# Will this change to a Trainium2 kernel pass its check?

The kernel runs 3 model parts in a row (persimmon, moonl, qwen317) on the 8 cores of one Trainium2 chip. It is written with Tile and Bass and kept as a source tree under src/, which a build step joins into one file. The check builds it, runs it in the instruction-level simulator with the race detector on, and compares the outputs with a reference. The source before the change passes.

## The change

~~~diff
--- a/src/common/exchange.py
+++ b/src/common/exchange.py
@@ -3,10 +3,9 @@
 from concourse.replica_groups import get_cc_xor_peer_info
 CORES = 8
 ALL = [list(range(CORES))]
-def engines(mask, i):
+def engines(mask):
     able = [1 << e for e in range(16) if mask >> e & 1]
-    at = 2 * i % len(able)
-    return able[at] | able[at + 1]
+    return sum(able[:8])
 class Exchange:
     def __init__(self, job):
         self.job, self.call, self.used = job, None, 0
@@ -26,7 +25,7 @@
         self.send(dst, src, repeat="R p k i -> S p R k i")
     def stack_rows(self, dst, src):
         self.send(dst, src, repeat="R p n -> S (R p) n")
-    def to_first(self, pages, before=0):
+    def to_first(self, pages):
         sem = self.call.sems[self.used]
         self.used += 1
         for arm in self.job.tc.SwitchCoreId([mybir.EngineType.Pool], n=128):
@@ -34,13 +33,12 @@
             first = arm.logical - rank
             if rank:
                 peer = get_cc_xor_peer_info(arm.logical, rank)
-                for i, (page, rows) in enumerate(pages):
-                    mask = engines(peer.peer_dma_mask, before + i)
-                    to = dict(pid=peer.peer_pid, routing_id=peer.peer_routing_id, dma_engine_mask=mask)
+                for page, rows in pages:
+                    to = dict(pid=peer.peer_pid, routing_id=peer.peer_routing_id, dma_engine_mask=engines(peer.peer_dma_mask))
                     self.call.remote_dma(page[16 * rank : 16 * rank + 16, :], rows, remote_sem=sem, **to)
             else:
                 masks = [get_cc_xor_peer_info(first + r, r).peer_dma_mask for r in range(1, CORES)]
-                count = sum(engines(m, before + i).bit_count() for m in masks for i in range(len(pages)))
+                count = sum(engines(m).bit_count() for m in masks) * len(pages)
                 self.call.wait_inc(sem, count, acquire=[page[:] for page, _ in pages])
     def store_own(self, out, pages, tiles):
         for t, (_, rows) in zip(tiles, pages):
--- a/src/ending.py
+++ b/src/ending.py
@@ -33,6 +33,7 @@
         begun = gate_up.blocks(0, range(0, 1))
         qwen317_plan.load_weights(job, [begun])
         moonl_plan.load_down(job, [begun])
+        qwen317_plan.load_output(job, [begun])
         gate_up.blocks(0, range(1, 3))
         summed = middle.sum_columns(job, 2, m.banks[6])
         gated = gate_up.blocks(0, range(3, HIDDEN_BLOCKS))
@@ -49,10 +50,10 @@
     x.gather(m.group2[:], own[:])
     down(4, 0, 1)
     with job.section():
-        gate_up.blocks(2, range(1))
+        read = gate_up.blocks(2, range(2))
+        qwen317_plan.load_values(job, [read])
         enter.columns(job, m.recv5, m.banks[6])
-        read = gate_up.blocks(2, range(1, 2))
-        qwen317_plan.load_values(job, [read])
+        gate_up.blocks(2, range(2, 3))
         job.act.preload_act_table_set("natural_log_exp_and_others")
         enter.measure(job, m.banks[7])
         project.project(job, m.banks[5])
@@ -60,11 +61,9 @@
     for sent in early:
         x.gather(*sent)
     with job.section():
-        gate_up.blocks(2, range(2, 3))
         attend.turn(job, flip_bank)
         gated = gate_up.blocks(2, range(3, HIDDEN_BLOCKS))
         job.result([m.group2], [gated])
-        qwen317_plan.load_output(job, [gated])
         finish.clear(job, [gated])
         job.act.preload_act_table_set("natural_log_exp_and_others")
         scored = attend.scores(job, m.banks[5])
--- a/src/handover.py
+++ b/src/handover.py
@@ -34,13 +34,13 @@
     with job.section():
         copies, _ = mlp.down(job, 5, out, banks, (), range(1))
         ready = enter.latent(job, 0, own, normed, m.banks[6])
-        copies += mlp.down(job, 5, out, banks, (), range(1, 2))[0]
+        copies += mlp.down(job, 5, out, banks, (), range(1, 3))[0]
         lat = enter.flip_latent(job, 0, ready, m.banks[7])
         job.touch(out)
     x.gather(m.latent0[:], lat[:])
     with job.section():
         squared = turn_entry(job, 1, m.banks[4])
-        rest, lowered = mlp.down(job, 5, out, banks, (), range(2, 4))
+        rest, lowered = mlp.down(job, 5, out, banks, (), range(3, 4))
         job.result([out], [*copies, *rest])
     x.scatter(m.recv5[:], out[:])
     with job.section():
@@ -50,14 +50,16 @@
         project.turn_tables(job, m.banks[4], [lowered])
         projection.arrange(0)
         ready = enter.latent(job, 1, own, normed, m.banks[6])
+        qwen317_plan.load_keys(job, range(2), [job.P.last()])
         asked = projection.queries(0)
         job.result([m.tokens0], [asked])
         lat = enter.flip_latent(job, 1, ready, m.banks[7])
     x.gather(m.latent1[:], lat[:])
     return projection
 def down_and_entry(job):
-    m, x, banks = job.mem, job.exchange, job.mem.ring(0, 1, 2, 3)
+    m, x, banks, pages = job.mem, job.exchange, job.mem.ring(0, 1, 2, 3), tail.pages(job)
     job.tail_marks, job.xT_marks, job.normed_mark, job.latn_read = [None, None], [None, None], None, None
+    job.kcache_marks = [None] * 4
     projection = second_half(job, banks, *first_half(job, banks))
     units = attention.begin(job, projection.marks)
     steps = units.tiles(ORDER, job.send_rows)
@@ -65,9 +67,8 @@
         projection.keys_values(0)
         advance(steps, 2)
         tail.rows_out(job, (5,), m.ring(4, 5, 7))
-    pages = tail.pages(job)
-    for i in range(0, 6, 2):
-        x.to_first(pages[i : i + 2], i)
+    for i in (0, 2, 4):
+        x.to_first(pages[i : i + 2])
     with job.section():
         advance(steps, 2)
         projection.banks, projection.swap_banks = m.ring(0, 1, 7), m.ring(4)
@@ -75,13 +76,10 @@
         asked = projection.queries(1)
         job.result([m.tokens1], [asked])
         full = projection.keys_values(1)
+        qwen317_plan.load_keys(job, range(2, 4), [full])
+        qwen317_plan.load_small(job, [asked])
     with job.tc.If(job.rank < 1):
         x.store_own(job.outs[0], pages, range(6))
-        x.store_others(job.outs[0], pages[:4], range(4))
-    with job.section():
-        qwen317_plan.load_small(job, [asked])
-        qwen317_plan.load_keys(job, [full])
-    with job.tc.If(job.rank < 1):
-        x.store_others(job.outs[0], pages[4:], range(4, 6))
+        x.store_others(job.outs[0], pages, range(6))
     return units, steps
 
--- a/src/moonl/plan.py
+++ b/src/moonl/plan.py
@@ -25,8 +25,8 @@
     put("latent1", (128, 8, 4, 32), BF16, 43008, (5, 7))
     put("v2", (128, 5, 256), BF16, 45056, (7, 8))
     put("krT", (128, 5, 128), BF16, 47616, (7, 8))
-    put("wq2", (128, 12, 384), BF16, 49152, (4, 7))
-    put("wkv", (128, 12, 448), BF16, 58368, (4, 7))
+    put("wkv", (128, 12, 448), BF16, 49152, (4, 7))
+    put("wq2", (128, 12, 384), BF16, 59904, (4, 7))
     put("wlift", (128, 3, 512), BF16, 69120, (4, 7))
     put("wgu", (128, 12, 1024), BF16, 73728, (5, 10))
     put("wo2", (128, 2, 1536), BF16, 98304, (5, 8))
--- a/src/qwen317/plan.py
+++ b/src/qwen317/plan.py
@@ -35,11 +35,12 @@
     put("twice3", (128, 32), BF16, 106144, (9, 11))
     put("y3", (128, 2048), BF16, 90112, (11, 11))
     put("y2", (16, 2048), BF16, 94208, (11, 11))
-def load_keys(job, after):
+def load_keys(job, parts, after):
     m = job.mem
     job.touch(m.kcache)
     src = job.ins["qwen317_k_past"].rearrange("b o (p j) e -> p (b o) (j e)", j=4)
-    job.kcache_marks = [job.stream.load(m.kcache[:, 4 * i : 4 * i + 4, :], src[:, 4 * i : 4 * i + 4], after) for i in range(4)]
+    for i in parts:
+        job.kcache_marks[i] = job.stream.load(m.kcache[:, 4 * i : 4 * i + 4, :], src[:, 4 * i : 4 * i + 4], after)
 def load_values(job, after):
     m = job.mem
     job.touch(m.vcache)
~~~

## Review

The change touches exchange.py, ending.py, handover.py and two plan files. In src/common/exchange.py, who increments and who waits on the semaphore of to_first, and how are semaphores and engine masks chosen?

~~~text
$ cat -n src/common/exchange.py | sed -n '1,50p'
1	from contextlib import contextmanager
2	from concourse import mybir
3	from concourse.replica_groups import get_cc_xor_peer_info
4	CORES = 8
5	ALL = [list(range(CORES))]
6	def engines(mask, i):
7	    able = [1 << e for e in range(16) if mask >> e & 1]
8	    at = 2 * i % len(able)
9	    return able[at] | able[at + 1]
10	class Exchange:
11	    def __init__(self, job):
12	        self.job, self.call, self.used = job, None, 0
13	    @contextmanager
14	    def block(self, buffers, sends):
15	        with self.job.tc.collective(replica_groups=ALL, sems=sends, shared_outs=buffers) as self.call:
16	            self.used = 0
17	            yield
18	    def send(self, dst, src, **pattern):
19	        sem = self.call.sems[self.used]
20	        self.used += 1
21	        count = self.call.remote_dma_broadcast_einops(dst, src, remote_sem=sem, **pattern)
22	        self.call.wait_inc(sem, count, acquire=[dst])
23	    def scatter(self, dst, src):
24	        self.send(dst, src, rearrange="R (S i) n -> S (R i) n")
25	    def gather(self, dst, src):
26	        self.send(dst, src, repeat="R p k i -> S p R k i")
27	    def stack_rows(self, dst, src):
28	        self.send(dst, src, repeat="R p n -> S (R p) n")
29	    def to_first(self, pages, before=0):
30	        sem = self.call.sems[self.used]
31	        self.used += 1
32	        for arm in self.job.tc.SwitchCoreId([mybir.EngineType.Pool], n=128):
33	            rank = arm.logical % CORES
34	            first = arm.logical - rank
35	            if rank:
36	                peer = get_cc_xor_peer_info(arm.logical, rank)
37	                for i, (page, rows) in enumerate(pages):
38	                    mask = engines(peer.peer_dma_mask, before + i)
39	                    to = dict(pid=peer.peer_pid, routing_id=peer.peer_routing_id, dma_engine_mask=mask)
40	                    self.call.remote_dma(page[16 * rank : 16 * rank + 16, :], rows, remote_sem=sem, **to)
41	            else:
42	                masks = [get_cc_xor_peer_info(first + r, r).peer_dma_mask for r in range(1, CORES)]
43	                count = sum(engines(m, before + i).bit_count() for m in masks for i in range(len(pages)))
44	                self.call.wait_inc(sem, count, acquire=[page[:] for page, _ in pages])
45	    def store_own(self, out, pages, tiles):
46	        for t, (_, rows) in zip(tiles, pages):
47	            self.job.sp.dma_start(out[128 * t : 128 * t + 16, :], rows)
48	    def store_others(self, out, pages, tiles):
49	        for t, (page, _) in zip(tiles, pages):
50	            self.job.sp.dma_start(out[128 * t + 16 : 128 * t + 128, :], page[16:, :])
~~~

Lines 29 to 44 of src/common/exchange.py show one semaphore per to_first and a receiver count summed per page from the same mask function. In src/handover.py, in which order do the sections place latent gathers, page sends and stores in the old code?

~~~text
$ cat -n src/handover.py | sed -n '1,80p'
1	from src.common.attend import advance
2	from src.moonl import attention, enter, project
3	from src.moonl.config import HALVES, ORDER
4	from src.persimmon import mlp, tail
5	from src.qwen317 import plan as qwen317_plan
6	def turn_entry(job, half, bank):
7	    marks = tail.rows_out(job, HALVES[half], job.mem.ring(6, 7))
8	    job.tail_marks[half] = marks[-1:]
9	    return enter.square(job, half, enter.columns(job, half, marks, bank), bank, "moonl_g_a")
10	def first_half(job, banks):
11	    m, x = job.mem, job.exchange
12	    for t in range(5):
13	        out = job.send_rows()
14	        with job.section():
15	            if t == 3:
16	                project.widen_angles(job)
17	                attention.silence_copy(job)
18	            wait = job.up_ready, *job.wdn_marks
19	            if t == 4:
20	                copies, _ = mlp.down(job, t, out, banks, wait, range(2))
21	                squared = turn_entry(job, 0, m.banks[4])
22	                copies += mlp.down(job, t, out, banks, wait, range(2, 4))[0]
23	            else:
24	                copies, _ = mlp.down(job, t, out, banks, wait)
25	            job.result([out], copies)
26	        x.scatter(getattr(m, f"recv{t}")[:], out[:])
27	    with job.section():
28	        own, normed = enter.norm(job, 0, squared, m.banks[5])
29	    x.gather(m.tokens0[:], own[:])
30	    return own, normed
31	def second_half(job, banks, own, normed):
32	    m, x, out = job.mem, job.exchange, job.send_rows()
33	    projection = project.Projection(job)
34	    with job.section():
35	        copies, _ = mlp.down(job, 5, out, banks, (), range(1))
36	        ready = enter.latent(job, 0, own, normed, m.banks[6])
37	        copies += mlp.down(job, 5, out, banks, (), range(1, 2))[0]
38	        lat = enter.flip_latent(job, 0, ready, m.banks[7])
39	        job.touch(out)
40	    x.gather(m.latent0[:], lat[:])
41	    with job.section():
42	        squared = turn_entry(job, 1, m.banks[4])
43	        rest, lowered = mlp.down(job, 5, out, banks, (), range(2, 4))
44	        job.result([out], [*copies, *rest])
45	    x.scatter(m.recv5[:], out[:])
46	    with job.section():
47	        own, normed = enter.norm(job, 1, squared, m.banks[5])
48	    x.gather(m.tokens1[:], own[:])
49	    with job.section():
50	        project.turn_tables(job, m.banks[4], [lowered])
51	        projection.arrange(0)
52	        ready = enter.latent(job, 1, own, normed, m.banks[6])
53	        asked = projection.queries(0)
54	        job.result([m.tokens0], [asked])
55	        lat = enter.flip_latent(job, 1, ready, m.banks[7])
56	    x.gather(m.latent1[:], lat[:])
57	    return projection
58	def down_and_entry(job):
59	    m, x, banks = job.mem, job.exchange, job.mem.ring(0, 1, 2, 3)
60	    job.tail_marks, job.xT_marks, job.normed_mark, job.latn_read = [None, None], [None, None], None, None
61	    projection = second_half(job, banks, *first_half(job, banks))
62	    units = attention.begin(job, projection.marks)
63	    steps = units.tiles(ORDER, job.send_rows)
64	    with job.section():
65	        projection.keys_values(0)
66	        advance(steps, 2)
67	        tail.rows_out(job, (5,), m.ring(4, 5, 7))
68	    pages = tail.pages(job)
69	    for i in range(0, 6, 2):
70	        x.to_first(pages[i : i + 2], i)
71	    with job.section():
72	        advance(steps, 2)
73	        projection.banks, projection.swap_banks = m.ring(0, 1, 7), m.ring(4)
74	        projection.arrange(1)
75	        asked = projection.queries(1)
76	        job.result([m.tokens1], [asked])
77	        full = projection.keys_values(1)
78	    with job.tc.If(job.rank < 1):
79	        x.store_own(job.outs[0], pages, range(6))
80	        x.store_others(job.outs[0], pages[:4], range(4))
~~~

The order of sections in src/handover.py is printed through line 80, with asked at line 53 before latent1. In src/qwen317/plan.py, at which offsets and phases do kcache, vcache and the output weights lie, and what do their loads wait for?

~~~text
$ cat -n src/qwen317/plan.py | sed -n '1,71p'
1	import numpy as np
2	from src.common.arena import BF16, F32
3	EIGHT = ("core_a", "core_b", "hbm")
4	SHARDS = {
5	    **{f"qwen317_w_{n}": (None, EIGHT) for n in "qkv"},
6	    **{f"qwen317_{n}_past": (None, EIGHT, None, None) for n in "kv"},
7	    "qwen317_w_o": (EIGHT, None),
8	}
9	def place(mem):
10	    put = mem.place
11	    put("kcache", (128, 16, 512), BF16, 49152, (8, 11))
12	    put("wo3", (128, 2, 2048), BF16, 65536, (8, 11))
13	    put("wq3", (128, 16, 256), BF16, 106496, (9, 10))
14	    put("wkv3", (128, 2, 16, 128), BF16, 114688, (9, 10))
15	    put("vcache", (128, 16, 4, 128), BF16, 122880, (9, 11))
16	    put("heads3", (128, 2, 128), BF16, 73728, (11, 11))
17	    put("partials3", (128, 2048), BF16, 98304, (11, 11))
18	    put("gain3", (32, 2, 128), BF16, 206432, (8, 11))
19	    put("angles3", (32, 2, 64), BF16, 206944, (8, 11))
20	    put("turn3", (32, 2, 2, 128), F32, 207200, (8, 11))
21	    put("pick", (32, 2), F32, 209248, (8, 11))
22	    put("width_gain3", (128, 16), BF16, 210240, (8, 11))
23	    for i, name in enumerate(("x3T", "h3T", "squares3", "spread_q")):
24	        put(name, (128, 16, 32), BF16, 196608 + 1024 * i, (10, 11))
25	    for i, name in enumerate(("qk3", "turned3", "crossed3")):
26	        put(name, (32, 2, 128), F32, 200704 + 1024 * i, (10, 11))
27	    put("p3", (32, 512), BF16, 203776, (10, 11))
28	    put("junk3", (32, 128), F32, 104448, (10, 11))
29	    put("qkr3", (32, 2, 128), BF16, 104960, (10, 11))
30	    put("v3", (32, 128), BF16, 105472, (10, 11))
31	    put("pT3", (128, 128), BF16, 105728, (10, 11))
32	    put("new3", (32, 32), BF16, 105984, (10, 11))
33	    put("stats3", (32, 16), F32, 106048, (10, 11))
34	    put("ones3", (128, 2), BF16, 106112, (9, 11))
35	    put("twice3", (128, 32), BF16, 106144, (9, 11))
36	    put("y3", (128, 2048), BF16, 90112, (11, 11))
37	    put("y2", (16, 2048), BF16, 94208, (11, 11))
38	def load_keys(job, after):
39	    m = job.mem
40	    job.touch(m.kcache)
41	    src = job.ins["qwen317_k_past"].rearrange("b o (p j) e -> p (b o) (j e)", j=4)
42	    job.kcache_marks = [job.stream.load(m.kcache[:, 4 * i : 4 * i + 4, :], src[:, 4 * i : 4 * i + 4], after) for i in range(4)]
43	def load_values(job, after):
44	    m = job.mem
45	    job.touch(m.vcache)
46	    src = job.ins["qwen317_v_past"].rearrange("b o (p j) e -> p (b o) j e", j=4)
47	    job.vcache_marks = [job.stream.load(m.vcache[:, 4 * i : 4 * i + 4], src[:, 4 * i : 4 * i + 4], after) for i in range(4)]
48	def load_weights(job, after):
49	    m, load = job.mem, job.stream.load
50	    job.touch(m.wq3, m.wkv3)
51	    job.wqkv3_marks = []
52	    for n, dst in (("q", m.wq3[:]), ("k", m.wkv3[:, 0]), ("v", m.wkv3[:, 1])):
53	        w = job.ins[f"qwen317_w_{n}"].rearrange("(p k) c -> p k c", k=16)
54	        job.wqkv3_marks.append(load(dst, w, after))
55	def load_output(job, after):
56	    job.touch(job.mem.wo3)
57	    wo = job.ins["qwen317_w_o"].rearrange("(k p) c -> p k c", p=128)
58	    job.wo3_mark = job.stream.load(job.mem.wo3[:], wo, after)
59	def load_small(job, after):
60	    m, ins, load = job.mem, job.ins, job.stream.load
61	    job.touch(m.gain3, m.angles3, m.pick, m.width_gain3)
62	    job.small3_marks = [load(m.width_gain3[:], ins["qwen317_g_a"].rearrange("(p k) -> p k", k=16), after)]
63	    for j, n in enumerate(("g_qn", "g_kn")):
64	        g = ins[f"qwen317_{n}"].rearrange("(o c) -> o c", o=1).broadcast_to([32, 128])
65	        job.small3_marks.append(load(m.gain3[:, j, :], g, after))
66	    for j, n in enumerate(("cos", "sin")):
67	        job.small3_marks.append(load(m.angles3[:, j, :], ins[f"qwen317_{n}"].broadcast_to([32, 64]), after))
68	    table, rows = np.zeros((32, 2), np.float32), np.arange(32)
69	    table[rows, rows % 2] = 1.0
70	    pick = job.nc.inline_tensor(table, name="pick")
71	    job.small3_marks.append(load(m.pick[:], pick[:, :], after))
~~~

The loads call job.stream.load with a list of instructions to wait for. In src/common/stream.py, on which queue do the loads run, and how is each load ordered after the instructions in its list?

~~~text
$ cat -n src/common/stream.py | sed -n '1,21p'
1	from src.common.order import Mark, hold
2	class Stream:
3	    def __init__(self, job, depth):
4	        self.job, self.depth, self.count = job, depth, 0
5	        self.sems = [job.tc.alloc_semaphore(f"load{i}") for i in range(depth)]
6	    def load(self, dst, src, after=()):
7	        sp, lap, sem = self.job.sp, self.count // self.depth, self.sems[self.count % self.depth]
8	        if lap:
9	            sp.wait_ge(sem, 16 * lap)
10	        hold(sp, *after)
11	        sp.dma_start(dst, src).then_inc(sem, 16)
12	        self.count += 1
13	        return Mark(sem, 16 * lap + 16)
14	class Batch:
15	    def __init__(self, job, engine, name):
16	        self.engine, self.sem, self.count = engine, job.tc.alloc_semaphore(name), 0
17	    def load(self, dst, src):
18	        self.engine.dma_start(dst, src).then_inc(self.sem, 16)
19	        self.count += 1
20	    def landed(self):
21	        return Mark(self.sem, 16 * self.count)
~~~

The changed order of gate_up.blocks, load_values and load_output is in src/ending.py, of which nothing is printed outside the change. In which order do the sections of that file place gate_up.blocks, load_values and load_output in the old code?

~~~text
$ cat -n src/ending.py | sed -n '1,80p'
1	from src.common.warm import keep
2	from src.moonl import middle, mlp, tail
3	from src.moonl import plan as moonl_plan
4	from src.moonl.config import HIDDEN_BLOCKS, WIDTH
5	from src.qwen317 import attend, enter, finish, prepare, project
6	from src.qwen317 import plan as qwen317_plan
7	def fillers(job):
8	    job.key_marks = [None] * 8
9	    return [lambda bank, pair=pair: prepare.flip_keys(job, pair, bank) for pair in range(8)]
10	def run(job, attended, left):
11	    m, x = job.mem, job.exchange
12	    banks, flip_bank = m.ring(0, 1, 2, 3), m.banks[4]
13	    gate_up, rows = mlp.GateUp(job), tail.Rows(job)
14	    def down(*tiles):
15	        for t in tiles:
16	            out = job.send_rows()
17	            with job.section():
18	                copies, _ = mlp.down(job, t, out, banks, gate_up.ready, m.token_rows if t == 4 else None)
19	                job.result([out, m.token_rows] if t == 4 else [out], copies)
20	            if t == 4:
21	                x.stack_rows(m.recv5[:, :WIDTH], m.token_rows[112:128, :])
22	            x.scatter(getattr(m, f"recv{t}")[:, :WIDTH], out[:, :WIDTH])
23	    with job.section():
24	        summed = middle.sum_columns(job, 1, m.banks[6])
25	        copies = [fill(m.banks[i % 4]) for i, fill in enumerate(left)]
26	        rooted = middle.root(job, summed, m.banks[4])
27	        middle.token_residual(job, m.ring(5, 6, 7))
28	        own = middle.norm(job, rooted)
29	        for copy in copies:
30	            copy()
31	    x.gather(m.group1[:], own[:])
32	    with job.section():
33	        begun = gate_up.blocks(0, range(0, 1))
34	        qwen317_plan.load_weights(job, [begun])
35	        moonl_plan.load_down(job, [begun])
36	        gate_up.blocks(0, range(1, 3))
37	        summed = middle.sum_columns(job, 2, m.banks[6])
38	        gated = gate_up.blocks(0, range(3, HIDDEN_BLOCKS))
39	        job.result([m.group0], [gated])
40	        gate_up.blocks(1, range(2))
41	        job.act.preload_act_table_set("natural_log_exp_and_others")
42	        rooted = middle.root(job, summed, m.banks[7])
43	        gated = gate_up.blocks(1, range(2, HIDDEN_BLOCKS))
44	        job.result([m.group1], [gated])
45	        own = middle.norm(job, rooted)
46	        enter.selections(job)
47	        prepare.tables(job)
48	        prepare.clear(job, [job.V.last()])
49	    x.gather(m.group2[:], own[:])
50	    down(4, 0, 1)
51	    with job.section():
52	        gate_up.blocks(2, range(1))
53	        enter.columns(job, m.recv5, m.banks[6])
54	        read = gate_up.blocks(2, range(1, 2))
55	        qwen317_plan.load_values(job, [read])
56	        job.act.preload_act_table_set("natural_log_exp_and_others")
57	        enter.measure(job, m.banks[7])
58	        project.project(job, m.banks[5])
59	        early = [tail.columns_out(job, g, m.banks[6 + g]) for g in range(2)]
60	    for sent in early:
61	        x.gather(*sent)
62	    with job.section():
63	        gate_up.blocks(2, range(2, 3))
64	        attend.turn(job, flip_bank)
65	        gated = gate_up.blocks(2, range(3, HIDDEN_BLOCKS))
66	        job.result([m.group2], [gated])
67	        qwen317_plan.load_output(job, [gated])
68	        finish.clear(job, [gated])
69	        job.act.preload_act_table_set("natural_log_exp_and_others")
70	        scored = attend.scores(job, m.banks[5])
71	        softened = attend.soften(job, m.banks[5], scored)
72	        divided = attend.divide(job, softened)
73	    down(2)
74	    with job.section():
75	        attend.flip_weights(job, flip_bank, divided)
76	    down(3)
77	    with job.section():
78	        mixed = attend.values(job, m.banks[5])
79	        y3 = finish.product(job, mixed, banks)
80	    x.stack_rows(m.partials3[:], y3)
~~~

The plan lines place kcache at 49152 to 65536, so its first half lies on wkv under the change and its last part on wq2. In src/moonl/project.py, which instructions read wq2?

~~~text
$ cat -n src/moonl/project.py | sed -n '1,80p'
1	from concourse import mybir
2	from src.common.order import hold
3	from src.common.tables import swap
4	from src.moonl.config import BLOCKS, HALVES, HEADS, LATENT_BLOCKS, PLAIN, SCALE, TILES, TURNED
5	Op, Act = mybir.AluOpType, mybir.ActivationFunctionType
6	def widen_angles(job):
7	    m, pool = job.mem, job.pool
8	    job.touch(m.angles2, m.wide_angles)
9	    hold(pool, *job.angle2_marks)
10	    for j in range(2):
11	        for part in range(4):
12	            dst = m.wide_angles[:, j, :, 32 * part : 32 * part + 32]
13	            sign = -1.0 if j == 1 and part % 2 == 0 else 1.0
14	            job.widened = job.G.tick(pool.tensor_scalar(dst, m.angles2[:, j], sign, None, Op.mult))
15	def turn_tables(job, bank, after):
16	    m, pe, act = job.mem, job.pe, job.act
17	    job.touch(m.turn2_0, m.turn2_1, m.wide_angles, m.table16, bank.pair)
18	    for j, table in enumerate((m.turn2_0, m.turn2_1)):
19	        hold(pe, job.widened, bank.free)
20	        for t in range(TILES):
21	            last = pe.transpose(bank.b16[:, 128 * t : 128 * t + 128], m.wide_angles[:, j, t, :], job.ident)
22	        hold(act, job.P.tick(last), *after)
23	        src = bank.b16[:, : 128 * TILES].rearrange("p (t i) -> p t i", t=TILES)
24	        bank.free = job.turn2_ready = job.A.tick(act.activation(table[:], src, Act.Copy, scale=SCALE))
25	    job.touch(m.qrz)
26	    hold(job.pool, *after, job.G.last())
27	    for h in range(HEADS):
28	        other = slice(TURNED - TURNED * h, 2 * TURNED - TURNED * h)
29	        job.qr_cleared = job.G.tick(job.pool.memset(m.qrz[other, h], 0.0))
30	        hold(job.pool, job.qr_cleared)
31	class Projection:
32	    def __init__(self, job):
33	        m = job.mem
34	        self.job, self.banks, self.swap_banks = job, m.ring(0, 1, 2, 3), m.ring(4, 5)
35	        self.marks = {n: [None] * TILES for n in ("qn", "qr", "kn", "kr", "v")}
36	        self.turned = self.moved = None
37	    def columns(self, half, weights, blocks, source):
38	        job, pe, width = self.job, self.job.pe, 128 * len(HALVES[half])
39	        bank = self.banks.next()
40	        job.touch(bank.pair)
41	        hold(pe, bank.free)
42	        for k in range(blocks):
43	            last = pe.matmul(bank.f32[:, :width], weights(k), source(k), start=k == 0, stop=k == blocks - 1)
44	        return bank, job.P.tick(last)
45	    def note(self, name, half, mark):
46	        for t in HALVES[half]:
47	            self.marks[name][t] = mark
48	    def queries(self, half):
49	        job, m, pe, dve, act, V = self.job, self.job.mem, self.job.pe, self.job.dve, self.job.act, self.job.V
50	        tokens, tiles = getattr(m, f"tokens{half}"), HALVES[half]
51	        width, part = 128 * len(tiles), slice(tiles[0], tiles[-1] + 1)
52	        source = lambda k: tokens[:, :, k, :]
53	        by_core = lambda ap: ap.rearrange("p (r t i) -> p r t i", r=8, t=len(tiles))
54	        by_tile = lambda ap: ap.rearrange("p t (r i) -> p r t i", r=8)
55	        job.touch(m.wq2, m.qnT, m.qrz, m.table16, m.turn2_0, m.turn2_1, m.qraw, m.qt, m.qx)
56	        hold(pe, *job.wq2_marks)
57	        raw = m.qraw[:, :width]
58	        bank, full = self.columns(half, lambda k: m.wq2[:, k, 256:], BLOCKS, source)
59	        hold(act, full, self.turned)
60	        dst = by_tile(raw.rearrange("p (t c) -> p t c", t=len(tiles)))
61	        bank.free = copied = job.A.tick(act.activation(dst, by_core(bank.f32[:, :width]), Act.Copy))
62	        for h in range(HEADS):
63	            bank, full = self.columns(half, lambda k: m.wq2[:, k, PLAIN * h : PLAIN * h + PLAIN], BLOCKS, source)
64	            hold(act, full)
65	            dst = by_tile(m.qnT[:, h, part, :])
66	            bank.free = job.A.tick(act.activation(dst, by_core(bank.f32[:, :width]), Act.Copy, scale=SCALE))
67	            self.note("qn", half, bank.free)
68	        swapped = self.swap_banks.next()
69	        job.touch(swapped.pair)
70	        hold(pe, copied, swapped.free)
71	        done = job.P.tick(pe.matmul(swapped.f32[:, :width], swap(job), raw, start=True, stop=True))
72	        flat = lambda t: t[:, part, :].rearrange("p t c -> p (t c)")
73	        hold(dve, copied, job.turn2_ready)
74	        dve.tensor_tensor(m.qt[:, :width], raw, flat(m.turn2_0), Op.mult)
75	        hold(dve, done)
76	        swapped.free = V.tick(dve.tensor_tensor(m.qx[:, :width], swapped.f32[:, :width], flat(m.turn2_1), Op.mult))
77	        hold(dve, swapped.free)
78	        for h in range(HEADS):
79	            rows = slice(TURNED * h, TURNED * h + TURNED)
80	            dst = m.qrz[rows, h, part, :].rearrange("p t c -> p (t c)")
~~~

The first key load under the change waits for job.P.last() after enter.latent(1) in src/handover.py. In src/moonl/enter.py, which PE instructions read wkv, and what does the last PE instruction of latent cover?

~~~text
$ cat -n src/moonl/enter.py | sed -n '1,80p'
1	from concourse import mybir
2	from src.common.columns import roots
3	from src.common.norms import inverse_root
4	from src.common.order import hold
5	from src.common.tables import all_columns, column
6	from src.moonl.config import BLOCKS, EPS, LATENT, LATENT_BLOCKS, WIDTH, places, rows
7	Op, Act = mybir.AluOpType, mybir.ActivationFunctionType
8	def columns(job, half, marks, bank):
9	    m, pe, n = job.mem, job.pe, rows(half)
10	    src = getattr(m, f"rows{half}")
11	    job.touch(src, m.table16, bank.pair)
12	    hold(pe, bank.free)
13	    for k in range(BLOCKS):
14	        hold(pe, marks[k // 4])
15	        last = pe.transpose(bank.b16[:, n * k : n * k + n], src[:n, 128 * k : 128 * k + 128], job.ident[:n, :n])
16	    return job.P.tick(last)
17	def by_block(ap, n):
18	    return ap[:, : n * BLOCKS].rearrange("p (k r) -> p k r", k=BLOCKS)
19	def square(job, half, turned, bank, gain):
20	    m, act, dve, n = job.mem, job.act, job.dve, rows(half)
21	    flat = bank.b16[:, : n * BLOCKS]
22	    job.touch(m.squaresT_in, m.scaledT_in, m.xT, m.vec_cols, bank.pair)
23	    hold(act, turned)
24	    squared = job.A.tick(act.activation(m.squaresT_in[:, : n * BLOCKS], flat, Act.Square))
25	    hold(dve, squared)
26	    spread = all_columns(job, gain, BLOCKS).unsqueeze(2).broadcast_to([128, BLOCKS, n])
27	    read = job.V.tick(dve.tensor_tensor(by_block(m.scaledT_in, n), by_block(bank.b16, n), spread, Op.mult))
28	    hold(act, read)
29	    by_tile = flat.rearrange("p (k t i) -> p t k i", k=BLOCKS, i=16)
30	    for tiles in ((0, 1), (2,)) if half == 0 else ((3, 4),):
31	        at = tiles[0] % 3
32	        bank.free = job.A.tick(act.activation(m.xT[:, places(tiles)], by_tile[:, at : at + len(tiles)], Act.Copy))
33	    job.xT_marks[half] = bank.free
34	    return squared, read
35	def norm(job, half, squared, bank):
36	    m, n, (squared, read) = job.mem, rows(half), squared
37	    out, squares = getattr(m, f"own{half}"), by_block(m.squaresT_in, n)
38	    job.touch(m.squaresT_in, m.scaledT_in, m.rootsT_in)
39	    rooted = roots(job, lambda k: squares[:, k, :], BLOCKS, m.rootsT_in[:, :n], bank, 1.0 / WIDTH, EPS, squared)
40	    hold(job.dve, read, rooted)
41	    spread = m.rootsT_in[:, :n].unsqueeze(1).broadcast_to([128, BLOCKS, n])
42	    normed = job.V.tick(job.dve.tensor_tensor(out[:], by_block(m.scaledT_in, n), spread, Op.mult))
43	    job.result([out], [normed])
44	    return out, [normed]
45	def latent(job, half, own, flipped, bank):
46	    m, n, pe, act, dve = job.mem, rows(half), job.pe, job.act, job.dve
47	    lat, room, spin = m.latn, m.room3, m.lat32
48	    job.touch(own, m.wkv, lat, room, spin, m.own_angles, bank.pair)
49	    hold(pe, *flipped, job.wkv_mark, bank.free)
50	    for k in range(BLOCKS):
51	        last = pe.matmul(bank.f32[:n, :448], own[:, k, :], m.wkv[:, k, :], start=k == 0, stop=k == BLOCKS - 1)
52	    full = job.P.tick(last)
53	    hold(act, full, job.latn_read)
54	    squared = job.A.tick(act.activation(lat[:n, :LATENT], bank.f32[:n, :LATENT], Act.Square, accum_out=room[:n, 2:3]))
55	    scaled = inverse_root(job, room[:n, 3:4], room[:n, 2:3], 1.0 / LATENT, EPS, squared)
56	    hold(dve, scaled, *job.angle2_marks)
57	    dve.tensor_scalar(lat[:n, :LATENT], bank.f32[:n, :LATENT], room[:n, 3:4], None, Op.mult)
58	    cos, sin = m.own_angles[:n, half, 0, :], m.own_angles[:n, half, 1, :]
59	    lo, hi = bank.f32[:n, LATENT : LATENT + 32], bank.f32[:n, LATENT + 32 : LATENT + 64]
60	    for i, (a, b) in enumerate(((lo, cos), (hi, sin), (hi, cos), (lo, sin))):
61	        bank.free = job.V.tick(dve.tensor_tensor(spin[:n, 32 * i : 32 * i + 32], a, b, Op.mult))
62	    hold(dve, bank.free)
63	    for copy in range(2):
64	        at = LATENT + 64 * copy
65	        dve.tensor_tensor(lat[:n, at : at + 32], spin[:n, 0:32], spin[:n, 32:64], Op.subtract)
66	        ready = job.V.tick(dve.tensor_tensor(lat[:n, at + 32 : at + 64], spin[:n, 64:96], spin[:n, 96:128], Op.add))
67	    return ready
68	def flip_latent(job, half, ready, flip_bank):
69	    m, n, pe, act = job.mem, rows(half), job.pe, job.act
70	    out, lat = getattr(m, f"ownlat{half}"), m.latn
71	    job.touch(lat, m.table16, m.vec_cols, flip_bank.pair)
72	    hold(pe, ready, flip_bank.free)
73	    for k in range(LATENT_BLOCKS + 1):
74	        piece = flip_bank.b16[:, n * k : n * k + n]
75	        last = pe.transpose(piece, lat[:n, 128 * k : 128 * k + 128], job.ident[:n, :n])
76	    job.latn_read = job.P.tick(last)
77	    hold(act, job.latn_read)
78	    for k in range(LATENT_BLOCKS):
79	        act.activation(out[:, k, :], flip_bank.b16[:, n * k : n * k + n], Act.Copy, scale=column(job, "moonl_g_c", k))
80	    flip_bank.free = job.A.tick(act.activation(out[:, 3, :], flip_bank.b16[:, 3 * n : 4 * n], Act.Copy))
~~~

Stream.load holds on marks from src/common/order.py before its DMA starts, as src/common/stream.py line 10 shows. In order.py, what do Clock.last, Mark, hold, Known and Ring guarantee?

~~~text
$ cat -n src/common/order.py | sed -n '1,36p'
1	from typing import NamedTuple
2	class Mark(NamedTuple):
3	    sem: object
4	    n: int
5	class Clock:
6	    def __init__(self, tc, name):
7	        self.sem, self.n = tc.alloc_semaphore(name), 0
8	    def tick(self, inst):
9	        inst.then_inc(self.sem, 1)
10	        self.n += 1
11	        return Mark(self.sem, self.n)
12	    def last(self):
13	        return Mark(self.sem, self.n)
14	class Known:
15	    counts = {}
16	    @classmethod
17	    def nothing(cls):
18	        cls.counts = {}
19	def hold(engine, *marks):
20	    latest = {}
21	    for m in marks:
22	        if m is not None and m.n > Known.counts.get((id(engine), id(m.sem)), 0):
23	            if id(m.sem) not in latest or m.n > latest[id(m.sem)].n:
24	                latest[id(m.sem)] = m
25	    for key, m in latest.items():
26	        Known.counts[id(engine), key] = m.n
27	        engine.wait_ge(m.sem, m.n)
28	class Ring:
29	    def __init__(self, items):
30	        self.items, self.k = list(items), 0
31	    def next(self):
32	        self.k += 1
33	        return self.items[(self.k - 1) % len(self.items)]
34	class Slot:
35	    def __init__(self, t):
36	        self.t, self.free = t, None
~~~

The change and the plan lines print the placements of wkv, wq2, wlift, kcache, wo3 and vcache. Which lines of src read or write these tensors, and which read the marks that guard them?

~~~text
$ grep -rnE 'wkv\b|wq2|wlift|kcache|wo3|vcache|small3_marks|to_first|tail\.pages|def pages|load_projections' src
src/handover.py:68:    pages = tail.pages(job)
src/handover.py:70:        x.to_first(pages[i : i + 2], i)
src/qwen317/plan.py:11:    put("kcache", (128, 16, 512), BF16, 49152, (8, 11))
src/qwen317/plan.py:12:    put("wo3", (128, 2, 2048), BF16, 65536, (8, 11))
src/qwen317/plan.py:15:    put("vcache", (128, 16, 4, 128), BF16, 122880, (9, 11))
src/qwen317/plan.py:40:    job.touch(m.kcache)
src/qwen317/plan.py:42:    job.kcache_marks = [job.stream.load(m.kcache[:, 4 * i : 4 * i + 4, :], src[:, 4 * i : 4 * i + 4], after) for i in range(4)]
src/qwen317/plan.py:45:    job.touch(m.vcache)
src/qwen317/plan.py:47:    job.vcache_marks = [job.stream.load(m.vcache[:, 4 * i : 4 * i + 4], src[:, 4 * i : 4 * i + 4], after) for i in range(4)]
src/qwen317/plan.py:56:    job.touch(job.mem.wo3)
src/qwen317/plan.py:58:    job.wo3_mark = job.stream.load(job.mem.wo3[:], wo, after)
src/qwen317/plan.py:62:    job.small3_marks = [load(m.width_gain3[:], ins["qwen317_g_a"].rearrange("(p k) -> p k", k=16), after)]
src/qwen317/plan.py:65:        job.small3_marks.append(load(m.gain3[:, j, :], g, after))
src/qwen317/plan.py:67:        job.small3_marks.append(load(m.angles3[:, j, :], ins[f"qwen317_{n}"].broadcast_to([32, 64]), after))
src/qwen317/plan.py:71:    job.small3_marks.append(load(m.pick[:], pick[:, :], after))
src/qwen317/enter.py:23:    hold(dve, read, *job.small3_marks)
src/qwen317/enter.py:41:    hold(dve, scaled, *job.small3_marks)
src/qwen317/finish.py:20:    job.touch(m.heads3, m.wo3, m.y3)
src/qwen317/finish.py:21:    rows, weights = (lambda g: m.heads3[:, g, :]), (lambda g, cut: m.wo3[:, g, cut])
src/qwen317/finish.py:22:    marks, _ = partial_sums(job, banks, rows, GROUP, weights, CHUNKS, m.y3, (mixed, job.wo3_mark))
src/qwen317/prepare.py:7:    job.touch(m.kcache, m.table16, bank.pair)
src/qwen317/prepare.py:8:    hold(pe, bank.free, job.kcache_marks[pair // 2])
src/qwen317/prepare.py:10:        src = m.kcache[:, 2 * pair + i // 4, 128 * (i % 4) : 128 * (i % 4) + 128]
src/qwen317/prepare.py:13:    dst = m.kcache[:, 2 * pair : 2 * pair + 2, :].rearrange("p b k -> p (b k)")
src/qwen317/prepare.py:15:        job.touch(m.kcache, bank.pair)
src/qwen317/prepare.py:26:    hold(pool, *job.small3_marks)
src/qwen317/attend.py:24:    job.touch(m.spread_q, m.kcache, bank.pair)
src/qwen317/attend.py:27:        last = pe.matmul(bank.f32[:ROWS, :], m.spread_q[:, b, :], m.kcache[:, b, :], start=b == 0, stop=b == SEQUENCES - 1)
src/qwen317/attend.py:64:    job.touch(m.pT3, m.new3, m.vcache, m.v3, bank.pair)
src/qwen317/attend.py:65:    hold(pe, job.pT3_ready, job.new3_ready, bank.free, *job.vcache_marks)
src/qwen317/attend.py:72:            last = pe.matmul(out[:, GROUP * b : GROUP * b + GROUP], m.vcache[:, b, j, :], m.pT3[:, at : at + GROUP], start=False, stop=ends)
src/moonl/project.py:55:        job.touch(m.wq2, m.qnT, m.qrz, m.table16, m.turn2_0, m.turn2_1, m.qraw, m.qt, m.qx)
src/moonl/project.py:56:        hold(pe, *job.wq2_marks)
src/moonl/project.py:58:        bank, full = self.columns(half, lambda k: m.wq2[:, k, 256:], BLOCKS, source)
src/moonl/project.py:63:            bank, full = self.columns(half, lambda k: m.wq2[:, k, PLAIN * h : PLAIN * h + PLAIN], BLOCKS, source)
src/moonl/project.py:102:        job.touch(m.wlift, m.knT, m.v2, m.latp)
src/moonl/project.py:103:        hold(pe, job.wlift_mark, *self.moved)
src/moonl/project.py:106:            bank, full = self.columns(half, lambda k: m.wlift[:, k, 256 * h : 256 * h + PLAIN], LATENT_BLOCKS, source)
src/moonl/project.py:111:        values = m.wlift[:].rearrange("p k (h e) -> p k h e", h=HEADS)
src/moonl/plan.py:28:    put("wq2", (128, 12, 384), BF16, 49152, (4, 7))
(56 lines in all)
~~~

The list of uses stopped at 40 of 56 lines, so it did not show every line. In src/moonl/plan.py, what do the loads of wkv and wq2 wait for, and in which order do they run?

~~~text
$ cat -n src/moonl/plan.py | sed -n '76,117p'
76	def load_projections(job, after):
77	    m, ins, load = job.mem, job.ins, job.stream.load
78	    job.touch(m.wq2, m.wkv, m.wlift, m.angles2, m.own_angles, m.core_flags)
79	    odd = job.rank % 2
80	    by_block = lambda name: ins[f"moonl_{name}"].rearrange("(k p) c -> p k c", p=128)
81	    job.wkv_mark = load(m.wkv[:], by_block("w_kv"), after)
82	    job.wq2_marks = []
83	    for h in range(2):
84	        for first, width, at in ((0, 128, 128 * h), (128, 64, 256 + 64 * h)):
85	            src = by_block("w_q")[:, :, bass.ds(odd * 192 + (192 * h + first), width)]
86	            job.wq2_marks.append(load(m.wq2[:, :, at : at + width], src, after))
87	    job.wlift_mark = load(m.wlift[:], by_block("w_lift")[:, :, bass.ds(odd * 256, 512)], after)
88	    job.angle2_marks = []
89	    for j, n in enumerate(("cos", "sin")):
90	        src = ins[f"moonl_{n}"]
91	        job.angle2_marks.append(load(m.angles2[:, j], src.rearrange("(t p) c -> p t c", p=128)))
92	        for t in range(5):
93	            half, at = t // 3, 16 * (t % 3)
94	            own = src[bass.ds(job.rank * 16 + 128 * t, 16), :]
95	            job.angle2_marks.append(load(m.own_angles[at : at + 16, half, j, :], own))
96	    values = [[1.0 - core % 2, 1.0 if core == SOURCE else 0.0] for core in range(8)]
97	    flags = job.nc.inline_tensor(np.repeat(np.array(values, np.float32)[:, None], 128, axis=1), name="core_flags")
98	    job.flag_mark = load(m.core_flags[:], flags[bass.ds(job.rank, 1)].rearrange("o p f -> p (o f)"))
99	def load_attention(job, after):
100	    m, odd = job.mem, job.rank % 2
101	    job.touch(m.wo2)
102	    wo = job.ins["moonl_w_o"][bass.ds(odd * 128, 256), :].rearrange("(k p) c -> p k c", p=128)
103	    job.wo2_mark = job.stream.load(m.wo2[:], wo, after)
104	def load_gate_up(job, after):
105	    m, load = job.mem, job.stream.load
106	    job.touch(m.wgu)
107	    job.wgu_marks = []
108	    for j, n in enumerate(("gate", "up")):
109	        w = job.ins[f"moonl_w_{n}"].rearrange("(k p) c -> p k c", p=128)
110	        for i in range(2):
111	            ks = slice(6 * i, 6 * i + 6)
112	            job.wgu_marks.append(load(m.wgu[:, ks, 512 * j : 512 * j + 512], w[:, ks, :], after))
113	def load_down(job, after):
114	    m = job.mem
115	    job.touch(m.wdn2)
116	    w = job.ins["moonl_w_down"].rearrange("(k p) c -> p k c", p=128)
117	    job.wdn2_marks = [job.stream.load(m.wdn2[:, k : k + 2, :], w[:, k : k + 2, :], after) for k in (0, 2)]
~~~

src/moonl/plan.py lines 81 to 87 hold wkv and wq2 on the same mark. The first 80 lines of src/moonl/project.py show queries reading wq2 on PE. In the remaining lines, which engine do the mark asked and the mark full come from, and what do arrange and keys_values read?

~~~text
$ cat -n src/moonl/project.py | sed -n '80,121p'
80	            dst = m.qrz[rows, h, part, :].rearrange("p t c -> p (t c)")
81	            self.turned = V.tick(dve.tensor_tensor(dst, m.qt[rows, :width], m.qx[rows, :width], Op.add))
82	        self.note("qr", half, self.turned)
83	        return full
84	    def arrange(self, half):
85	        job, m, tiles, marks = self.job, self.job.mem, HALVES[half], []
86	        latent, part = getattr(m, f"latent{half}"), slice(tiles[0], tiles[-1] + 1)
87	        job.touch(m.krT, m.latp)
88	        by_tile = lambda ap: ap.rearrange("p t (r i) -> p r t i", r=8)
89	        for k in range(LATENT_BLOCKS + 1):
90	            dst = m.latp[:, k, part, :] if k < LATENT_BLOCKS else m.krT[:, part, :]
91	            src = latent[:, :, k, :].rearrange("p r (t i) -> p r t i", i=16)
92	            if k % 2:
93	                marks.append(job.A.tick(job.act.activation(by_tile(dst), src, Act.Copy)))
94	            else:
95	                marks.append(job.V.tick(job.dve.tensor_copy(by_tile(dst), src)))
96	        self.moved = marks[:LATENT_BLOCKS]
97	        self.note("kr", half, marks[-1])
98	        job.result([latent], marks[-2:])
99	    def keys_values(self, half):
100	        job, m, pe, dve, act, tiles = self.job, self.job.mem, self.job.pe, self.job.dve, self.job.act, HALVES[half]
101	        part, width = slice(tiles[0], tiles[-1] + 1), 128 * len(tiles)
102	        job.touch(m.wlift, m.knT, m.v2, m.latp)
103	        hold(pe, job.wlift_mark, *self.moved)
104	        source = lambda k: m.latp[:, k, part, :].rearrange("p t c -> p (t c)")
105	        for h in range(HEADS):
106	            bank, full = self.columns(half, lambda k: m.wlift[:, k, 256 * h : 256 * h + PLAIN], LATENT_BLOCKS, source)
107	            hold(act, full)
108	            dst = m.knT[:, h, part, :].rearrange("p t c -> p (t c)")
109	            bank.free = job.A.tick(act.activation(dst, bank.f32[:, :width], Act.Copy))
110	            self.note("kn", half, bank.free)
111	        values = m.wlift[:].rearrange("p k (h e) -> p k h e", h=HEADS)
112	        for t in tiles:
113	            bank = self.banks.next()
114	            job.touch(bank.pair)
115	            hold(pe, bank.free)
116	            for k in range(LATENT_BLOCKS):
117	                last = pe.matmul(bank.f32[:, :256], m.latp[:, k, t, :], values[:, k, :, PLAIN:], start=k == 0, stop=k == LATENT_BLOCKS - 1)
118	            full = job.P.tick(last)
119	            hold(dve, full)
120	            bank.free = self.marks["v"][t] = job.V.tick(dve.tensor_copy(m.v2[:, t, :], bank.f32[:, :256]))
121	        return full
~~~

GateUp is built in src/ending.py line 13 from src/moonl/mlp.py, and the change moves one of its blocks ahead of the exchange. In that file, which banks and slots do blocks use, and which instruction do the returned marks stand for?

~~~text
$ cat -n src/moonl/mlp.py | sed -n '1,52p'
1	from concourse import mybir
2	from src.common.order import Ring, Slot, hold
3	from src.common.products import partial_sums
4	from src.moonl.config import BLOCKS, GROUPS, HIDDEN_BLOCKS, PLACES, WIDTH
5	Op, Act = mybir.AluOpType, mybir.ActivationFunctionType
6	class GateUp:
7	    def __init__(self, job):
8	        m = job.mem
9	        self.job, self.banks = job, m.ring(0, 1, 2, 3)
10	        self.silus = Ring([Slot(m.silu0), Slot(m.silu1)])
11	    def blocks(self, group, which):
12	        job, m, pe, act, dve = self.job, self.job.mem, self.job.pe, self.job.act, self.job.dve
13	        tokens, tiles = getattr(m, f"group{group}"), GROUPS[group]
14	        width, first = 128 * len(tiles), PLACES[tiles[0]]
15	        job.touch(m.wgu, m.hid2T, tokens)
16	        hold(pe, *job.wgu_marks)
17	        for h in which:
18	            slot, fulls, banks = self.silus.next(), [], [self.banks.next() for _ in range(2)]
19	            for j, bank in enumerate(banks):
20	                job.touch(bank.pair, slot.t)
21	                hold(pe, bank.free)
22	                for k in range(BLOCKS):
23	                    w = m.wgu[:, k, 512 * j + 128 * h : 512 * j + 128 * h + 128]
24	                    last = pe.matmul(bank.f32[:, :width], w, tokens[:, :, k, :], start=k == 0, stop=k == BLOCKS - 1)
25	                fulls.append(job.P.tick(last))
26	            hold(act, fulls[0], slot.free)
27	            banks[0].free = job.A.tick(act.activation(slot.t[:, :width], banks[0].f32[:, :width], Act.Silu))
28	            hold(dve, fulls[1], banks[0].free)
29	            order = dict(r=8, t=len(tiles))
30	            out = m.hid2T[:, h, first : first + len(tiles), :].rearrange("p t (r i) -> p r t i", r=8)
31	            gate = slot.t[:, :width].rearrange("p (r t i) -> p r t i", **order)
32	            up = banks[1].f32[:, :width].rearrange("p (r t i) -> p r t i", **order)
33	            banks[1].free = slot.free = job.V.tick(dve.tensor_tensor(out, gate, up, Op.mult))
34	        self.ready = slot.free
35	        return fulls[1]
36	def down(job, tile, out, banks, wait, tokens=None):
37	    m = job.mem
38	    job.touch(m.hid2T, m.wdn2)
39	    if tokens is not None:
40	        job.touch(tokens, m.res21, m.core_flags)
41	        hold(job.dve, job.flag_mark)
42	    rows = lambda k: m.hid2T[:, k, PLACES[tile], :]
43	    weights = lambda k, cut: m.wdn2[:, k, cut]
44	    last = slice(96, 128)
45	    def ahead(n, chunk):
46	        runs = tokens[last, :].rearrange("r (k p) -> r k p", k=16)[:, :, 32 * n : 32 * n + 32]
47	        columns = lambda ap: ap.rearrange("r (p k) -> r k p", k=16)
48	        owned = columns(m.res21[:, 512 * n : 512 * n + 512])
49	        add = job.dve.scalar_tensor_tensor(runs, owned, m.core_flags[:32, 1:2], columns(chunk[last, :]), Op.mult, Op.add)
50	        return job.V.tick(add)
51	    chunks, wait = range(WIDTH // 512), (wait, *job.wdn2_marks)
52	    return partial_sums(job, banks, rows, HIDDEN_BLOCKS, weights, chunks, out, wait, ahead=None if tokens is None else ahead)
~~~

GateUp.blocks returns a PE mark and holds bank.free before each reuse of a bank. The bounds on the engine mask and the peer masks stay unread, as do src/qwen317/enter.py and the rest of ending.py. What does the check give for the changed kernel?

## Verdict

1. The change loads kcache in two parts, swaps wkv and wq2, loads wo3 earlier, regroups blocks and stores, and sends pages on up to eight engines.
2. Weightiest: kcache parts 0 and 1 cover 49152 to 57344, inside wkv (49152 to 59904). Before, all parts waited for full. Now the mark is P.last() after enter.latent(1), whose matmuls (enter.py 51, 52) read wkv last; PE counts in order. Closed.
3. Parts 2 and 3 reach wq2; full (project.py 118) follows the PE reads in queries(1). Closed.
4. Both weight loads hold the same mark on SP (moonl/plan.py 81 to 87), covering the same bytes as before. Closed.
5. wo3 (65536 to 73728) waits for begun, a PE mark after those of keys_values(1); finish holds wo3_mark. Closed.
6. GateUp uses banks 0 to 3, enter.columns 6; every reuse holds bank.free, and vcache still follows a PE mark. Closed on those lines.
7. SP issues loads in order with lap waits (stream.py 8 to 11); in down_and_entry the loads precede the stores. No cycle seen.
8. Sender and receiver call the same mask function with the same peer arguments; each to_first has its own semaphore. Limits on the mask were not read: open, likely harmless.

Forecast: passes.

## The check

~~~text
tile_stack_persimmon_moonl_qwen317.py: 44 modules, 2403 lines
Relative error of output 0 in the simulator: 3.856e-03
Relative error of output 1 in the simulator: 5.229e-03
Relative error of output 2 in the simulator: 5.313e-03
1 passed
~~~

## What the pass rests on

The changed kernel passed with relative errors of at most 5.313e-03; the output does not name the guard that matters. The mark job.P.last() before the kcache load is the candidate. Which source lines now call load_keys and enter.latent?

~~~text
$ grep -rnE 'load_keys|enter\.latent|P\.last' src
src/handover.py:36:        ready = enter.latent(job, 0, own, normed, m.banks[6])
src/handover.py:52:        ready = enter.latent(job, 1, own, normed, m.banks[6])
src/handover.py:53:        qwen317_plan.load_keys(job, range(2), [job.P.last()])
src/handover.py:79:        qwen317_plan.load_keys(job, range(2, 4), [full])
src/qwen317/plan.py:38:def load_keys(job, parts, after):
~~~

The check may report a lost order through the race detector or through the read check. Where in the libraries is the text about potentially conflicting bytes raised?

~~~text
$ grep -rnE 'potentially conflicting|RaceCondition' lib/concourse
(library or docs, not printed)
~~~

The greps showed line 53 of src/handover.py as a single occurrence, but not the raise site of the read check, which stays open. With the mark removed from that load, does the check then fail, and with which message?

The mark job.P.last() at src/handover.py line 53 makes SP wait until the matmuls of enter.latent(1) on PE have read wkv (49152 to 59904) before the loads of kcache parts 0 and 1 overwrite 49152 to 57344. Both accesses lie in one section body. Without the mark SP should start the loads ahead of those matmuls, so that they read keys in place of weights or race with the DMA; the race detector should report the unordered pair, unless the read check comes first.

~~~diff
--- a/src/handover.py
+++ b/src/handover.py
@@ -50,7 +50,7 @@
         project.turn_tables(job, m.banks[4], [lowered])
         projection.arrange(0)
         ready = enter.latent(job, 1, own, normed, m.banks[6])
-        qwen317_plan.load_keys(job, range(2), [job.P.last()])
+        qwen317_plan.load_keys(job, range(2), [])
         asked = projection.queries(0)
         job.result([m.tokens0], [asked])
         lat = enter.flip_latent(job, 1, ready, m.banks[7])
~~~

The check should fail in the simulator, most likely with a RaceCondition between the DMA into kcache and PE reads of wkv in enter.latent; less likely the read check reports wkv as overwritten through kcache.

~~~text
tile_stack_persimmon_moonl_qwen317.py: 44 modules, 2403 lines
E   concourse.bass_interp.WorkerRaceCondition: Worker process crashed during simulation: 1 (exit code 1), 3 (exit code 1), 5 (exit code 1), 6 (exit code 1), 7 (exit code 1), 8 (exit code 1)
E   Worker 1 raised bass_rust.RaceCondition: Single-core race (core 0)
E   READ(timed_kernel/wkv_188) without proper synchronization with prior op WRITE(timed_kernel/kcache_252) that updates load1 to 80, but this READ only waited on load1 >= 64. The prior op is SDMA packets on HWDGE queue of SP (qSPDynamicHW) engines 0,1,2,3,4,5,6,7,8,9,10,11,12,13,14,15 (#69 on engine 0).
E   Prior Instruction I-3229 :  SP DMACopy wait:S[section_open]>=18 out=[dt.bfloat16@timed_kernel/kcache_252_set:[[8192, 128], [512, 4], [1, 512]]] in=[dt.bfloat16@qwen317_k_past_set:[[512, 128], [65536, 4], [1, 512]]] queue=qSPDynamicHW mode=Copy oob_is_err=True cce_op=AluOpType.bypass single_packet=False ant_dge_precooked=True  update:S[load1]+=16 layer=timed_kernel
E   Current Instruction I-3003 :  PE Matmult wait:S[section_result]>=17 out=[dt.float32@pair3_set:[[1024, 48], [1, 448]]] in=[dt.bfloat16@timed_kernel/wkv_188_set:[[5376, 128], [1, 448]], dt.bfloat16@timed_kernel/own0_213_set:[[576, 128], [1, 48]]] start_tensor_calc=True stop_tensor_calc=False tile_size=(128, 64) tile_position=(0, 0)  layer=timed_kernel
E   Prior WRITE AP: PhysicalAccessPattern(ap=[[8192, 128], [512, 4], [1, 512]], offset=0, dtype=dt.bfloat16, dynamic_ap_info=None, memref='timed_kernel/kcache_252', memsetref='timed_kernel/kcache_252_set', shape_register=None, bass_ap=None)
E   Current READ AP: PhysicalAccessPattern(ap=[[5376, 128], [1, 448]], offset=0, dtype=dt.bfloat16, dynamic_ap_info=None, memref='timed_kernel/wkv_188', memsetref='timed_kernel/wkv_188_set', shape_register=None, bass_ap=None)
E   Shadow view of prior WRITE:1384
E   Shadow view of current READ:1386
E   Prior Instruction Traceback:
E     File "test_sim_stack_persimmon_moonl_qwen317.py", line 1161, in test_tile_stack_persimmon_moonl_qwen317
E       _rtest()
E     File "test_sim_stack_persimmon_moonl_qwen317.py", line 867, in test_tile_stack_persimmon_moonl_qwen317
E       _ret = tile_stack_persimmon_moonl_qwen317_kernel(tc, ins, outs)
E     File "src/main.py:9, in tile_stack_persimmon_moonl_qwen317_kernel
E       schedule__run(common_job__Job(tc, ins, outs))
E     File "src/schedule.py:26, in schedule__run
E       units, steps = handover__down_and_entry(job)
E     File "src/handover.py:63, in handover__down_and_entry
E       projection = handover__second_half(job, banks, *handover__first_half(job, banks))
E     File "src/handover.py:53, in handover__second_half
E       qwen317_plan__load_keys(job, range(2), [])
E     File "src/qwen317/plan.py:43, in qwen317_plan__load_keys
E       job.kcache_marks[i] = job.stream.load(m.kcache[:, 4 * i : 4 * i + 4, :], src[:, 4 * i : 4 * i + 4], after)
E     File "src/common/stream.py:11, in load
E       sp.dma_start(dst, src).then_inc(sem, 16)
E   Current Instruction Traceback:
E     File "test_sim_stack_persimmon_moonl_qwen317.py", line 1161, in test_tile_stack_persimmon_moonl_qwen317
E       _rtest()
E     File "test_sim_stack_persimmon_moonl_qwen317.py", line 867, in test_tile_stack_persimmon_moonl_qwen317
E       _ret = tile_stack_persimmon_moonl_qwen317_kernel(tc, ins, outs)
E     File "src/main.py:9, in tile_stack_persimmon_moonl_qwen317_kernel
E       schedule__run(common_job__Job(tc, ins, outs))
E     File "src/schedule.py:26, in schedule__run
E       units, steps = handover__down_and_entry(job)
E     File "src/handover.py:63, in handover__down_and_entry
E       projection = handover__second_half(job, banks, *handover__first_half(job, banks))
E     File "src/handover.py:36, in handover__second_half
E       ready = moonl_enter__latent(job, 0, own, normed, m.banks[6])
E     File "src/moonl/enter.py:51, in moonl_enter__latent
E       last = pe.matmul(bank.f32[:n, :448], own[:, k, :], m.wkv[:, k, :], start=k == 0, stop=k == moonl_config__BLOCKS - 1)
E   caused by RuntimeError: in instruction I-3003: OpDebugInfo(OpDebugInfoData { op_name: None, tensorizer_id: None, filename: Some("tile_stack_persimmon_moonl_qwen317.py"), lineno: Some(1312), bass_funcname: Some("moonl_enter__latent"), kernel_name: Some("test_tile_stack_persimmon_moonl_qwen317:timed_kernel"), 
E   (The other workers' errors are in this exception's `raised`, and on stderr.)
1 failed
~~~

## Why

The change puts `wkv` at 49152 to 59904 and loads `kcache` parts 0 and 1 over 49152 to 57344 early. In `src/handover.py` line 53 these SP loads hold on `job.P.last()`, the PE count ticked after the `wkv` matmuls of `enter.latent(1)`; those of `enter.latent(0)` come earlier on PE. With the mark removed the run failed: core 0 raised a `RaceCondition` between the `kcache` load at offset 0 and the PE read of `wkv` in `enter.latent(0)`, line 36. That isolates the mark; it does not test the `wo3` move, the regrouped blocks and stores, or the wider engine masks.

In these versions, `kcache` loads held behind a PE count that follows the last reads of the weights on their bytes passed; with parts 0 and 1 given no mark, the load of part 0 raced.

Read before the verdict: src/common/exchange.py:1-50, src/handover.py:1-80, src/qwen317/plan.py:1-71, src/common/stream.py:1-21, src/ending.py:1-80, src/moonl/project.py:1-80, src/moonl/enter.py:1-80, src/common/order.py:1-36, src/moonl/plan.py:76-117, src/moonl/project.py:80-121, src/moonl/mlp.py:1-52.
